# Will this change to a Trainium2 kernel pass its check?

The kernel runs 3 model parts in a row (beit, qwen317, starcoder3) on the 8 cores of one Trainium2 chip. It is written with Tile and Bass and kept as a source tree under src/, which a build step joins into one file. The check builds it, runs it in the instruction-level simulator with the race detector on, and compares the outputs with a reference. The source before the change passes.

## The change

~~~diff
--- a/src/common/arena.py
+++ b/src/common/arena.py
@@ -16,9 +16,9 @@
         assert at + size <= SBUF, (name, at + size)
         for other, _, _, at2, size2, born2, dies2 in rows[:i]:
             assert name != other and (at + size <= at2 or at2 + size2 <= at or dies < born2 or dies2 < born), (name, other)
-def place(nc, rows):
+def place(nc, base, rows):
     check(rows)
-    return SimpleNamespace(**{name: nc.alloc_sbuf_tensor_at(name, shape, dtype, offset=at) for name, shape, dtype, at, *_ in rows})
+    return SimpleNamespace(**{name: nc.alloc_sbuf_tensor_at(name, shape, dtype, offset=base + at) for name, shape, dtype, at, *_ in rows})
 def wide(k, w):
     return k.psum[:, w % 2 * 1024:w % 2 * 1024 + 1024]
 def narrow(k, n):
--- a/src/schedule.py
+++ b/src/schedule.py
@@ -7,9 +7,10 @@
 from src.starcoder3 import mlp as s_mlp, plan as star, tokens as s_tok
 def run(tc, ins, outs):
     nc = tc.nc
-    with nc.sbuf_tensor("arena", [128, arena.SBUF // 2], BF) as whole, nc.psum_tensor("psum", [128, 4096], F32) as psum:
-        print("ARENA", [(n, getattr(whole, n)) for n in dir(whole) if not n.startswith("_") and n in ("offset","address","addr","start","base","byte_offset","partition_offset","memloc","alloc_offset")], [n for n in dir(whole) if not n.startswith("_")])
-        t = arena.place(nc, consts.ROWS + beit.ROWS + qwen.ROWS + star.ROWS)
+    base = -(-nc.sbuf_base // 32) * 32
+    with nc.sbuf_tensor("arena", [128, arena.SBUF // 2], BF), nc.psum_tensor("psum", [128, 4096], F32) as psum:
+        print("ARENA", base, nc.sbuf_top, nc.sbuf_usable_end)
+        t = arena.place(nc, base, consts.ROWS + beit.ROWS + qwen.ROWS + star.ROWS)
         k = SimpleNamespace(tc=tc, nc=nc, ins=ins, outs=outs, s=sems.take(tc), t=t, psum=psum, load={})
         k.y = [nc.dram_tensor(f"y{i}_all", list(o.shape), BF) for i, o in enumerate(outs)]
         k.pid = nc.sync.partition_id()
~~~

## Review

The change adds a base offset to each placement in src/common/arena.py and computes it from nc.sbuf_base in src/schedule.py. What do the lines of src/common/arena.py say about the SBUF limit, the row check and the placement?

~~~text
$ cat -n src/common/arena.py | sed -n '1,60p'
1	from types import SimpleNamespace
2	from src.common.types import BF, F32
3	SBUF = 212_640
4	FIXED, BEIT_W, ACTS, QWEN_W = 0, 18_432, 43_008, 113_664
5	def stack(offset, born, dies, *items):
6	    rows = []
7	    for name, shape, dtype in items:
8	        size = 4 if dtype is F32 else 2
9	        for d in shape[1:]:
10	            size *= d
11	        rows.append((name, shape, dtype, offset, -(-size // 32) * 32, born, dies))
12	        offset += -(-size // 32) * 32
13	    return rows
14	def check(rows):
15	    for i, (name, _, _, at, size, born, dies) in enumerate(rows):
16	        assert at + size <= SBUF, (name, at + size)
17	        for other, _, _, at2, size2, born2, dies2 in rows[:i]:
18	            assert name != other and (at + size <= at2 or at2 + size2 <= at or dies < born2 or dies2 < born), (name, other)
19	def place(nc, rows):
20	    check(rows)
21	    return SimpleNamespace(**{name: nc.alloc_sbuf_tensor_at(name, shape, dtype, offset=at) for name, shape, dtype, at, *_ in rows})
22	def wide(k, w):
23	    return k.psum[:, w % 2 * 1024:w % 2 * 1024 + 1024]
24	def narrow(k, n):
25	    b = 4 + n % 4
26	    return k.psum[:, b * 512:b * 512 + 512]
27	def narrow16(k, n):
28	    return narrow(k, n).bitcast(BF)
~~~

The lines show SBUF = 212640 bytes, check bounding each row by it, and place passing the raw row offset to alloc_sbuf_tensor_at. Where do the libraries define sbuf_base, sbuf_top, sbuf_usable_end and alloc_sbuf_tensor_at?

~~~text
$ grep -rnE 'sbuf_base|sbuf_top|sbuf_usable_end|alloc_sbuf_tensor_at|def sbuf_tensor' lib/concourse
(library or docs, not printed)
~~~

The search pointed to lib/concourse/bass_core_rust.pyi lines 1023 to 1028 for the bounds, and 1303 and 1350 for the allocators. What do lines 1000 to 1060 state about the base, the top and the usable end?

~~~text
$ cat -n lib/concourse/bass_core_rust.pyi | sed -n '1000,1060p'
(library or docs, not printed)
~~~

What do lines 1285 to 1364 say an explicit offset is relative to?

~~~text
$ cat -n lib/concourse/bass_core_rust.pyi | sed -n '1285,1364p'
(library or docs, not printed)
~~~

Lines 1303 to 1311 of the stub give no meaning for offset, so its frame is still open. Which lines of src/ use arena, place, the arena's constants, other SBUF allocators or tile pools that could share bytes with the moved rows?

~~~text
$ grep -rnE 'arena\.(place|SBUF|stack|FIXED|BEIT_W|ACTS|QWEN_W)|sbuf_tensor|tile_pool|ROWS|whole|\.offset|const_ap' src
src/starcoder3/plan.py:5:A, Q = arena.ACTS, arena.QWEN_W
src/starcoder3/plan.py:6:ROWS = [
src/starcoder3/plan.py:8:    *stack(arena.BEIT_W, 4, 7, ("sup0_w", [128, 16, 768], BF)),
src/qwen317/plan.py:7:A = arena.ACTS
src/qwen317/plan.py:8:ROWS = [
src/qwen317/plan.py:10:    *stack(arena.QWEN_W, 0, 4, ("qqkv_w", [128, 16, 512], BF), ("qo_w", [128, 2, 2048], BF)),
src/qwen317/plan.py:11:    *stack(arena.QWEN_W + 24_576, 0, 5, ("qgu_w", [128, 2, 16, 768], BF), ("qdown_w", [128, 6, 2048], BF)),
src/schedule.py:10:    with nc.sbuf_tensor("arena", [128, arena.SBUF // 2], BF) as whole, nc.psum_tensor("psum", [128, 4096], F32) as psum:
src/schedule.py:11:        print("ARENA", [(n, getattr(whole, n)) for n in dir(whole) if not n.startswith("_") and n in ("offset","address","addr","start","base","byte_offset","partition_offset","memloc","alloc_offset")], [n for n in dir(whole) if not n.startswith("_")])
src/schedule.py:12:        t = arena.place(nc, consts.ROWS + beit.ROWS + qwen.ROWS + star.ROWS)
src/common/arena.py:21:    return SimpleNamespace(**{name: nc.alloc_sbuf_tensor_at(name, shape, dtype, offset=at) for name, shape, dtype, at, *_ in rows})
src/common/consts.py:3:ROWS = stack(
src/beit/plan.py:7:ROWS = [
src/beit/plan.py:11:    *stack(arena.BEIT_W, 0, 3, ("bqkv_w", [128, 8, 384], BF), ("bo_w", [128, 1024], BF), ("bup_w", [128, 8, 512], BF), ("bdown_w", [128, 4, 1024], BF)),
src/beit/plan.py:12:    *stack(arena.ACTS, 0, 0, ("bx", [128, 5, 1024], BF), ("bh0", [128, 8, 640], BF), ("bxn", [128, 2, 1024], BF)),
src/beit/plan.py:13:    *stack(arena.ACTS, 1, 3, ("bgot", [128, 5, 1024], BF), ("bhall", [128, 640, 8], BF)),
src/beit/plan.py:14:    *stack(arena.ACTS + 20_480, 1, 1, ("bpts", [128, 2, 640], BF), ("bmix", [128, 128], BF)),
src/beit/plan.py:15:    *stack(arena.ACTS + 24_576, 0, 3, ("bpart", [128, 5, 1024], BF), ("bxt", [128, 80, 8], F32), ("bhs", [128, 80, 8], BF)),
src/beit/plan.py:16:    *stack(arena.ACTS + 38_656, 0, 1, ("bqkv", [128, 5, 384], BF), ("bqkt", [128, 2, 640], BF), ("bpos", [128, 2, 1152], BF), ("bp", [128, 2, 2, 640], BF)),
src/beit/plan.py:17:    *stack(arena.ACTS + 38_656, 2, 3, ("bhr", [128, 2, 512], BF), ("bhidt", [128, 2, 512], BF)),
src/beit/plan.py:18:    *stack(arena.ACTS + 54_784, 0, 0, ("bxr", [80, 1024], BF), ("bbias", [128, 384], BF), ("bbiasf", [128, 384], F32)),
src/beit/plan.py:19:    *stack(arena.ACTS + 54_784, 1, 9, ("nx", [128, 512], F32), ("nsq", [128, 512], F32)),
src/beit/plan.py:20:    *stack(arena.ACTS + 59_392, 3, 4, ("by", [128, 80, 8], BF), ("brows", [80, 1024], BF)),
src/beit/plan.py:34:        yield f"bpos{e}", t.bpos[:, e, :], bass.AP(row.tensor, row.offset, [[1, 128], [1, 1152]]), None
~~~

place is called once, and the stub does not give the frame of offset. Which library files use sbuf_tensor_at with an offset or speak of reserved SBUF?

~~~text
$ grep -rnE 'sbuf_tensor_at|const_aps|ConstAPDatabase|SBUF_RESERVED|reserved.*SBUF|SBUF.*reserve' lib/concourse
(library or docs, not printed)
~~~

The grep pointed to lib/concourse/bass.py line 1423, a scratch at address 0. What do lines 1400 to 1470 say of its size and use?

~~~text
$ cat -n lib/concourse/bass.py | sed -n '1400,1470p'
(library or docs, not printed)
~~~

The scratch, 16384 bytes per partition by default, sits at address 0, and the frame of offset stays open. The offsets of the rows are partly printed. Which rows of src/starcoder3/plan.py, src/qwen317/plan.py, src/beit/plan.py and src/common/consts.py end highest in the arena?

~~~text
$ grep -rnE 'stack\(|\], (BF|F32)\)' src
src/starcoder3/plan.py:7:    *stack(12_288, 0, 9, ("srow", [1, 768], BF)),
src/starcoder3/plan.py:8:    *stack(arena.BEIT_W, 4, 7, ("sup0_w", [128, 16, 768], BF)),
src/starcoder3/plan.py:9:    *stack(Q, 5, 7, ("sup1_w", [128, 8, 768], BF), ("sdown0_w", [128, 2, 3072], BF)),
src/starcoder3/plan.py:10:    *stack(Q + 24_576, 6, 7, ("shall", [128, 256, 24], BF), ("sdown1_w", [128, 4, 3072], BF), ("sgot", [128, 2, 3072], BF)),
src/starcoder3/plan.py:11:    *stack(A + 33_280, 4, 7, ("sx", [128, 32, 24], F32), ("shs", [128, 32, 24], BF), ("sy", [128, 32, 24], BF), ("shr", [128, 2, 768], BF)),
src/starcoder3/plan.py:12:    *stack(A, 7, 7, ("spart", [128, 2, 3072], BF), ("shidt", [128, 2, 768], BF)),
src/starcoder3/plan.py:13:    *stack(A + 18_432, 7, 7, ("srows", [16, 2, 3072], BF)),
src/qwen317/plan.py:9:    *stack(4_096, 0, 9, ("qvec", [128, 104], BF), ("qvecf", [128, 104], F32), ("qms", [128, 2, 3], F32), ("qy", [128, 32, 16], BF), ("qrows", [32, 2048], BF)),
src/qwen317/plan.py:10:    *stack(arena.QWEN_W, 0, 4, ("qqkv_w", [128, 16, 512], BF), ("qo_w", [128, 2, 2048], BF)),
src/qwen317/plan.py:11:    *stack(arena.QWEN_W + 24_576, 0, 5, ("qgu_w", [128, 2, 16, 768], BF), ("qdown_w", [128, 6, 2048], BF)),
src/qwen317/plan.py:12:    *stack(A + 62_720, 0, 4, ("qcg", [128, 2, 3, 128], F32), ("qsg", [128, 2, 3, 128], F32), ("qcs", [128, 2, 2, 64], BF), ("qg", [128, 2, 128], BF)),
src/qwen317/plan.py:13:    *stack(A + 42_752, 3, 5, ("qhall", [128, 256, 16], BF)),
src/qwen317/plan.py:14:    *stack(A, 4, 5, ("qgot", [128, 2, 2048], BF), ("qpart", [128, 2, 2048], BF), ("qx", [128, 32, 16], F32)),
src/qwen317/plan.py:15:    *stack(A + 50_944, 3, 5, ("qhs", [128, 32, 16], BF)),
src/qwen317/plan.py:16:    *stack(A + 18_432, 4, 4, ("qn", [128, 2, 3, 128], F32), ("qsw", [128, 2, 3, 128], F32), ("qrot", [128, 2, 384], BF), ("qkt", [128, 3, 256], BF),
src/qwen317/plan.py:17:           ("qval", [128, 2, 128], BF), ("qp", [128, 4, 256], BF), ("qpts", [128, 512], BF), ("qmix", [128, 2, 256], BF)),
src/qwen317/plan.py:18:    *stack(A + 18_432, 5, 5, ("qact", [128, 2, 768], F32), ("qhr", [128, 2, 768], BF), ("qhidt", [128, 2, 768], BF)),
src/schedule.py:10:    with nc.sbuf_tensor("arena", [128, arena.SBUF // 2], BF) as whole, nc.psum_tensor("psum", [128, 4096], F32) as psum:
src/common/arena.py:5:def stack(offset, born, dies, *items):
src/common/consts.py:3:ROWS = stack(
src/common/consts.py:4:    0, 0, 9, ("ident", [128, 128], BF), ("flip", [128, 128], BF), ("mask", [128, 128], BF), ("sel", [128, 16], BF),
src/common/consts.py:5:    ("ones", [128, 128], F32), ("one", [1, 128], BF), ("eps", [128, 2], F32),
src/beit/plan.py:8:    *stack(1_920, 0, 9, ("bvec", [128, 64], BF), ("bvecf", [128, 64], F32), ("lsbo", [128, 8], F32), ("lsbd", [128, 8], F32),
src/beit/plan.py:9:           ("mx", [128, 4], F32), ("rs", [128, 4], F32), ("nsum", [128, 48], F32), ("nrstd", [128, 48], F32),
src/beit/plan.py:10:           ("bst", [128, 2, 2, 6], F32), ("bmv", [128, 5, 2], F32), ("brs", [128, 5], F32), ("brow", [1, 512], BF)),
src/beit/plan.py:11:    *stack(arena.BEIT_W, 0, 3, ("bqkv_w", [128, 8, 384], BF), ("bo_w", [128, 1024], BF), ("bup_w", [128, 8, 512], BF), ("bdown_w", [128, 4, 1024], BF)),
src/beit/plan.py:12:    *stack(arena.ACTS, 0, 0, ("bx", [128, 5, 1024], BF), ("bh0", [128, 8, 640], BF), ("bxn", [128, 2, 1024], BF)),
src/beit/plan.py:13:    *stack(arena.ACTS, 1, 3, ("bgot", [128, 5, 1024], BF), ("bhall", [128, 640, 8], BF)),
src/beit/plan.py:14:    *stack(arena.ACTS + 20_480, 1, 1, ("bpts", [128, 2, 640], BF), ("bmix", [128, 128], BF)),
src/beit/plan.py:15:    *stack(arena.ACTS + 24_576, 0, 3, ("bpart", [128, 5, 1024], BF), ("bxt", [128, 80, 8], F32), ("bhs", [128, 80, 8], BF)),
src/beit/plan.py:16:    *stack(arena.ACTS + 38_656, 0, 1, ("bqkv", [128, 5, 384], BF), ("bqkt", [128, 2, 640], BF), ("bpos", [128, 2, 1152], BF), ("bp", [128, 2, 2, 640], BF)),
src/beit/plan.py:17:    *stack(arena.ACTS + 38_656, 2, 3, ("bhr", [128, 2, 512], BF), ("bhidt", [128, 2, 512], BF)),
src/beit/plan.py:18:    *stack(arena.ACTS + 54_784, 0, 0, ("bxr", [80, 1024], BF), ("bbias", [128, 384], BF), ("bbiasf", [128, 384], F32)),
src/beit/plan.py:19:    *stack(arena.ACTS + 54_784, 1, 9, ("nx", [128, 512], F32), ("nsq", [128, 512], F32)),
src/beit/plan.py:20:    *stack(arena.ACTS + 59_392, 3, 4, ("by", [128, 80, 8], BF), ("brows", [80, 1024], BF)),
~~~

The rows printed put qdown_w highest. Two hazards are open: a base counted twice by the allocator, and rows against scratch. Which lines of src/ issue DMA from gpsimd or use a raw address that would depend on the moved rows?

~~~text
$ grep -rnE 'gpsimd\.(dma|remote|indirect|iota|partition|signal)|remote|address|addr|lower_ap|isa\(|TileContext|Bass\(|Bacc|dynamic_dma' src
src/schedule.py:11:        print("ARENA", [(n, getattr(whole, n)) for n in dir(whole) if not n.startswith("_") and n in ("offset","address","addr","start","base","byte_offset","partition_offset","memloc","alloc_offset")], [n for n in dir(whole) if not n.startswith("_")])
src/common/exchange.py:2:    return k.nc.gpsimd.remote_dma_broadcast_einops(
src/common/exchange.py:3:        out, in_, remote_sem=k.s.got[x], local_sem=k.s.sent[x], rearrange="R (S p) m f -> S (R p) m f", sizes={"p": 16})
src/common/exchange.py:5:    return k.nc.gpsimd.remote_dma_broadcast_einops(
src/common/exchange.py:6:        out, in_, remote_sem=k.s.got[x], local_sem=k.s.sent[x], repeat="R p m f -> S p m R f")
src/common/exchange.py:8:    return k.nc.gpsimd.remote_dma_broadcast_einops(
src/common/exchange.py:9:        out, in_, remote_sem=k.s.got[x], local_sem=k.s.sent[x], repeat="R (m p) f -> S m R p f", sizes={"p": 16})
src/common/exchange.py:11:    return k.nc.gpsimd.remote_sem_update_broadcast(remote_sem=k.s.credit[c], local_sem=k.s.credit_sent[c])
~~~

The grep showed remote DMA broadcasts on gpsimd in src/common/exchange.py at lines 2, 5 and 8, and a remote semaphore update at line 11. The printed library lines do not state the frame of offset. What do lines in docs say of absolute addresses, sbuf_tensor placement or the scratch that starts at address 0?

~~~text
$ grep -rnE 'absolute|DynamicDMAScratch|dynamic_dma_scratch|sbuf_tensor|carve-?out' docs
(library or docs, not printed)
~~~

The rings' place matters: the grep pointed to docs/trainium-docs/engines/05-dma-engines.md lines 368 to 381. What do lines 362 to 395 say of rings in SBUF under a kernel's tensors?

~~~text
$ cat -n docs/trainium-docs/engines/05-dma-engines.md | sed -n '362,395p'
(library or docs, not printed)
~~~

The rings sit in the scratch. Still open: whether alloc_sbuf_tensor_at counts offset from address 0 or from the base. Does the check accept the moved rows?

## Verdict

1. The change adds one constant, sbuf_base rounded up to 32, to the offset of each row in place (src/common/arena.py line 21). Shapes, semaphores, queues and instruction order stay as they are.
2. Overlap between rows: check (lines 14 to 18) compares offsets and lifetimes, and one common shift keeps each distance. No new pair of rows shares bytes. Closed.
3. Upper bound: the highest row printed is qdown_w. It ends at 113664 + 24576 + 49152 + 24576 = 211968, below SBUF = 212640 (line 3). The tensor "arena" already needs 212640 bytes above the base and passes today, so base + 211968 fits if offset is absolute. Closed on that condition.
4. Lower bound: the scratch, 16384 bytes per partition by default, starts at address 0. With absolute offsets, the old rows at 0 to 13824 lay on it. The new base lifts the rows off it.
5. Open: the stub does not give the frame of offset. If the allocator adds the base itself, it counts twice and the end passes the usable end: out of memory. The stub's note on hand placements against an end of the partition makes absolute likely.
6. Alignment: stack rounds sizes to 32 and base is a multiple of 32.
7. The double base weighs most; absolute offsets are more likely, so the kernel likely passes.

Forecast: passes.

## The check

~~~text
tile_stack_beit_qwen317_starcoder3.py: 31 modules, 1073 lines
Relative error of output 0 in the simulator: 3.371e-03
Relative error of output 1 in the simulator: 4.709e-03
Relative error of output 2 in the simulator: 5.296e-03
1 passed
~~~

## What the pass rests on

The changed kernel passed. Which values of base, sbuf_top and sbuf_usable_end does the ARENA line of check.log print, to be set against 211968?

~~~text
$ grep -rnE 'ARENA|passed' check.log
(not printed)
~~~

The ARENA line prints base 16512, sbuf_top 229344 and sbuf_usable_end 229368. qdown_w then ends at 16512 + 211968 = 228480 if offsets are absolute, which leaves 888 bytes. Does a base higher by 896, the next step of 32 past that room, make the placement fail?

The shifted rows fit at the upper end because base is low enough that the row that ends highest, qdown_w, stays below sbuf_usable_end; the 888 bytes of room leave space for a somewhat higher base too. With absolute offsets it ends at 16512 + 211968 = 228480. A base higher by 896 puts that end at 229376, 8 bytes above 229368. The check in src/common/arena.py does not see base, so alloc_sbuf_tensor_at should refuse the placement of qdown_w at the build, as out of memory.

~~~diff
--- a/src/schedule.py
+++ b/src/schedule.py
@@ -7,7 +7,7 @@
 from src.starcoder3 import mlp as s_mlp, plan as star, tokens as s_tok
 def run(tc, ins, outs):
     nc = tc.nc
-    base = -(-nc.sbuf_base // 32) * 32
+    base = -(-nc.sbuf_base // 32) * 32 + 896
     with nc.sbuf_tensor("arena", [128, arena.SBUF // 2], BF), nc.psum_tensor("psum", [128, 4096], F32) as psum:
         print("ARENA", base, nc.sbuf_top, nc.sbuf_usable_end)
         t = arena.place(nc, base, consts.ROWS + beit.ROWS + qwen.ROWS + star.ROWS)
~~~

At the build, alloc_sbuf_tensor_at should refuse qdown_w, whose end at 229376 lies past the usable end 229368. No core of the simulator should run.

~~~text
tile_stack_beit_qwen317_starcoder3.py: 31 modules, 1073 lines
src/main.py:14: in tile_stack_beit_qwen317_starcoder3_kernel
src/schedule.py:13: in schedule__run
src/common/arena.py:21: in common_arena__place
E   AssertionError: SBUF tensor timed_kernel/qdown_w_148 [204800, 229376) overlaps the runtime-reserved last 8 bytes [229368, 229376) of each SBUF partition; it must end at or below offset 229368
1 failed
~~~

## Why

The change passes because place in src/common/arena.py adds one base, 16512, to every row: the distances and lifetimes that check compares stay the same, and the highest row printed, qdown_w, ends at 16512 + 211968 = 228480, below sbuf_usable_end, 229368. The run with 896 more bytes bears out this bound: the build refused qdown_w at [204800, 229376) for overlapping the reserved last 8 bytes. That start equals 16512 + 896 + 187392, so offset counted from address 0 here. The runs do not isolate whether moving the rows up mattered, since the source before the change passes too.

In these versions, the kernel passed where qdown_w's shift (0 before the change), row offset and size added up to at most 228480, and was refused where they came to 229376.

Read before the verdict: src/common/arena.py:1-60, lib/concourse/bass_core_rust.pyi:1000-1060, lib/concourse/bass_core_rust.pyi:1285-1364, lib/concourse/bass.py:1400-1470, docs/trainium-docs/engines/05-dma-engines.md:362-395.
